# Will this change to a Trainium2 kernel pass its check?

The kernel runs 4 model parts in a row (deberta, vae, musicgen, opt350) on the 8 cores of one Trainium2 chip. It is written with Tile and Bass and kept as a source tree under src/, which a build step joins into one file. The check builds it, runs it in the instruction-level simulator with the race detector on, and compares the outputs with a reference. The source before the change passes.

## The change

~~~diff
--- a/src/common/arena.py
+++ b/src/common/arena.py
@@ -27,7 +27,8 @@
         self.serial = 0
     def sbuf(self, name, shape, dtype):
         base = name.split("#")[0]
-        return self.at(name, shape, dtype, self.offsets[base], self.sizes[base])
+        self.serial += 1
+        return self.at(f"{name}_{self.serial}", shape, dtype, self.offsets[base], self.sizes[base])
     def ring(self, name, slot, shape, dtype):
         size = mybir.dt.size(dtype) * _count(shape)
         size = -(-size // 32) * 32
--- a/src/common/consts.py
+++ b/src/common/consts.py
@@ -1,14 +1,15 @@
 import numpy as np
 from src.common.kit import ALU, BF16, CORES, F32, P, ds
 from src.common.stages import span
-HALF0, HALF1, LEFT, RIGHT, SELF, COLUMNS = 0, 1, 2, 10, 18, 26
+HALF0, HALF1, LOW, HIGH, COLUMNS = 0, 1, 2, 3, 4
 PLAN = [
     span("ident", 256, "start", "end"),
     span("flip", 256, "start", "d_attend"),
     span("flip32", 512, "start", "d_attend"),
     span("ident32", 512, "start", "end"),
     span("ones", 256, "start", "end"),
-    span("groups", 512, "start", "v_mix"),
+    span("groups", 32, "start", "v_mix"),
+    span("groupsT", 512, "start", "v_mix"),
     span("place", 4 * COLUMNS, "start", "end"),
     span("neghalf", 4 * 160, "start", "end"),
     span("zero", 2048, "end", "end"),
@@ -17,11 +18,8 @@
     t = np.zeros((CORES, P, COLUMNS), np.float32)
     for c in range(CORES):
         t[c, :, HALF0 + c % 2] = 1
-        t[c, :, SELF + c] = 1
-        if c:
-            t[c, :, LEFT + c - 1] = 1
-        if c + 1 < CORES:
-            t[c, :, RIGHT + c + 1] = 1
+        t[c, :, LOW] = c > 0
+        t[c, :, HIGH] = c + 1 < CORES
     return t
 class Consts:
     def __init__(self, kit):
@@ -29,15 +27,18 @@
         self.ident32 = kit.sb("ident32", [P], F32)
         self.ident = kit.sb("ident", [P], BF16)
         self.ones = kit.sb("ones", [P], BF16)
-        self.groups = kit.sb("groups", [P], F32)
+        self.to_group, self.from_group = kit.sb("groups", [8], F32), kit.sb("groupsT", [P], F32)
         self.place = kit.sb("place", [COLUMNS], F32)
         self.neghalf = kit.sb("neghalf", [160], F32)
         eye = nc.inline_tensor(np.eye(P, dtype=np.float32), name="eye")
-        block = nc.inline_tensor(np.kron(np.eye(P // 16), np.ones((16, 16))).astype(np.float32), name="blocks16")
+        member = np.kron(np.eye(P // 16), np.ones((16, 1))).astype(np.float32)
+        block, blockT = nc.inline_tensor(member, name="groups16"), nc.inline_tensor(member.T.copy(), name="groups16T")
         table = nc.inline_tensor(core_table(), name="core_table")
         nc.sync.dma_start(out=self.ident32[:], in_=eye[:, :])
         nc.scalar.dma_start(out=self.place[:], in_=table[ds(kit.pid, 1), :, :].rearrange("c p k -> (c p) k"))
-        nc.scalar.dma_start(out=self.groups[:], in_=block[:, :])
+        nc.gpsimd.dma_start(out=self.to_group[:], in_=block[:, :])
+        nc.gpsimd.dma_start(out=self.from_group[:8, :], in_=blockT[:, :])
+        self.inner = {"low": self.place[:, LOW : LOW + 1], "high": self.place[:, HIGH : HIGH + 1]}
         nc.vector.tensor_copy(self.ident[:], self.ident32[:])
         self.flip, flip32 = kit.sb("flip", [P], BF16), kit.sb("flip32", [P], F32)
         back = nc.inline_tensor(np.eye(P, dtype=np.float32)[::-1].copy(), name="flip")
--- a/src/common/exchange.py
+++ b/src/common/exchange.py
@@ -1,14 +1,43 @@
-from src.common.kit import GROUPS
+from concourse import mybir
+from concourse.replica_groups import get_cc_xor_peer_info
+from src.common.kit import BF16, CORES, GROUPS
+NODE = 128
+STORERS = (mybir.EngineType.Pool, mybir.EngineType.SP)
+def route(logical):
+    return get_cc_xor_peer_info(logical, logical % CORES)
 class Exchange:
     def __init__(self, kit):
         self.kit = kit
     def gather(self, dst, src, pattern):
-        self._send(dst, src, repeat=pattern)
+        self._send([(dst, src)], repeat=pattern)
+    def gather_all(self, pairs, pattern):
+        self._send(pairs, repeat=pattern)
     def scatter(self, dst, src, pattern):
-        self._send(dst, src, rearrange=pattern)
-    def _send(self, dst, src, **pattern):
-        with self.kit.tc.collective(replica_groups=GROUPS, shared_outs=[dst], sems=1) as cc:
+        self._send([(dst, src)], rearrange=pattern)
+    def _send(self, pairs, **pattern):
+        with self.kit.tc.collective(replica_groups=GROUPS, shared_outs=[d for d, _ in pairs], sems=1) as cc:
             (arrived,) = cc.sems
-            count = cc.remote_dma_broadcast_einops(dst, src, remote_sem=arrived, **pattern)
-            cc.wait_inc(arrived, count, acquire=[dst])
+            count = sum(cc.remote_dma_broadcast_einops(d, s, remote_sem=arrived, **pattern) for d, s in pairs)
+            cc.wait_inc(arrived, count, acquire=[d for d, _ in pairs])
+    def to_first(self, name, pieces):
+        kit = self.kit
+        inboxes = [kit.nc.dram_tensor(f"{name}_{i}", [CORES - 1, *rows.shape], BF16) for i, (rows, _) in enumerate(pieces)]
+        boxes = [box[:, :, :] for box in inboxes]
+        with kit.tc.collective(replica_groups=GROUPS, shared_outs=boxes, sems=1, stream=name) as cc:
+            (arrived,) = cc.sems
+            for arm in kit.tc.SwitchCoreId(STORERS, n=NODE):
+                rank = arm.logical % CORES
+                if rank:
+                    to = route(arm.logical)
+                    for box, (rows, _) in zip(inboxes, pieces):
+                        cc.remote_dma(box[rank - 1, :, :], rows, remote_sem=arrived, pid=to.peer_pid,
+                                      routing_id=to.peer_routing_id, dma_engine_mask=to.peer_dma_mask)
+                else:
+                    cc.wait_entry_barrier(synchronizes=boxes)
+                    queues = sum(bin(route(arm.logical + r).peer_dma_mask).count("1") for r in range(1, CORES))
+                    cc.wait_inc(arrived, queues * len(pieces), acquire=boxes)
+                    for box, (_, out) in zip(boxes, pieces):
+                        kit.nc.sync.dma_start(out=out[1:, :, :], in_=box)
+        for rows, out in pieces:
+            kit.nc.sync.dma_start(out=out[0, :, :], in_=rows)
 
--- a/src/common/kit.py
+++ b/src/common/kit.py
@@ -17,4 +17,7 @@
         if name not in self.kept:
             self.kept[name] = self.arena.sbuf(name, shape, dtype)
         return self.kept[name]
+    def new(self, name, shape, dtype=BF16):
+        self.kept[name] = self.arena.sbuf(name, shape, dtype)
+        return self.kept[name]
 
--- a/src/deberta/attend.py
+++ b/src/deberta/attend.py
@@ -11,6 +11,8 @@
 def run(kit):
     nc = kit.nc
     send, mixB = kit.sb("d_send", [8, c.OWN]), kit.sb("d_mixB", [4, c.OWN])
+    nc.gpsimd.memset(send[:], 0.0)
+    nc.gpsimd.memset(mixB[:], 0.0)
     kit.evac = Evac(kit, "va")
     for n, job in enumerate(jobs()):
         one(kit, n, *job)
@@ -18,11 +20,14 @@
     for half in (0, 1):
         nc.vector.tensor_scalar(out=send[rows, 4 * half : 4 * half + 4, :], in0=mixB[rows, :, :],
                                 scalar1=kit.consts.flag(half, rows), scalar2=None, op0=ALU.mult)
+    low, high, end = c.OWN_HEAD, c.OWN - c.EDGE, c.OWN
+    nc.vector.tensor_copy(send[:, 1:8, low : low + c.EDGE], send[:, 0:7, high - c.EDGE : high])
+    nc.vector.tensor_copy(send[:, 0:7, high:end], send[:, 1:8, low + c.EDGE : low + 2 * c.EDGE])
 def target(kit, rows, i):
     dst, first = (kit.sb("d_send", [8, c.OWN]), 2) if rows.start == 0 else (kit.sb("d_mixB", [4, c.OWN]), 1)
     if i < first:
         return dst[rows, 4 * i : 4 * i + 4, : c.OWN_HEAD]
-    return dst[rows, i - first, c.OWN_HEAD :]
+    return dst[rows, i - first, c.MAIN]
 def one(kit, n, rows, q, tile, skew, first, i):
     nc, ring, bank = kit.nc, kit.arena.ring, kit.arena.bank
     qT, kT, v = kit.kept[q], kit.kept["d_kT"], kit.kept["d_v"]
--- a/src/deberta/config.py
+++ b/src/deberta/config.py
@@ -1,7 +1,10 @@
 T, D, KT, HID, HT, E = 1280, 768, 6, 3072, 24, 64
 TILES = T // 128
 HEAD = 256
-OWN, OWN_HEAD = 160, 32
+OWN_HEAD, EDGE = 32, 2
+OWN = OWN_HEAD + EDGE + 128 + EDGE
+MAIN = slice(OWN_HEAD + EDGE, OWN - EDGE)
+WIDE = T + EDGE
 EPS = 1e-5
 SKEW_A = T + 9 * 128
 SKEW_B = T + 3 * 128
--- a/src/deberta/finish.py
+++ b/src/deberta/finish.py
@@ -9,14 +9,14 @@
     y0T = kit.sb("y0T", [c.KT, c.OWN])
     affine(kit, [y0T], v, par, "g_m", "b_m")
     rows = kit.sb("y0rows", [2, c.D])
-    for i, (at, n) in enumerate(((0, c.OWN_HEAD), (c.OWN_HEAD, P))):
-        acc = kit.arena.bank(2 + i, [c.KT, P], BF16, "y0")
+    for i, cols in enumerate((slice(0, c.OWN_HEAD), c.MAIN)):
+        n, acc = cols.stop - cols.start, kit.arena.bank(2 + i, [c.KT, P], BF16, "y0")
         for k in range(c.KT):
-            turn(kit, acc[:n, k, :], y0T[:, k, at : at + n])
+            turn(kit, acc[:n, k, :], y0T[:, k, cols])
         nc.scalar.copy(rows[:n, i, :], acc[:n, :, :].rearrange("p k c -> p (k c)"))
     out = kit.outs[0]
-    for i, n, at in ((0, c.OWN_HEAD, 0), (1, P, c.HEAD)):
-        full = nc.dram_tensor(f"y0_{i}", [8, n, c.D], BF16)
-        kit.exchange.gather(full[:, :, :], rows[:n, i, :], "R p c -> S R p c")
-        nc.sync.dma_start(out=out[at : at + 8 * n, :], in_=full[:, :, :].rearrange("r p c -> (r p) c"))
+    kit.exchange.to_first("y0", [
+        (rows[: c.OWN_HEAD, 0, :], out[: c.HEAD, :].rearrange("(r p) c -> r p c", r=8)),
+        (rows[:, 1, :], out[c.HEAD :, :].rearrange("(r p) c -> r p c", r=8)),
+    ])
 
--- a/src/deberta/plan.py
+++ b/src/deberta/plan.py
@@ -4,7 +4,7 @@
     span("d_rows", 256, "start", "d_finish"),
     span("d_cols", 4 * 63, "start", "d_finish"),
     span("d_x", 5 * 2 * c.D, "start", "d_tokens"),
-    span("d_xT", 2 * c.KT * c.T, "d_tokens", "d_project"),
+    span("d_xT", 2 * c.KT * c.WIDE, "d_tokens", "d_project"),
     span("d_wqkv", 3 * 2 * c.KT * 128, "start", "d_project"),
     span("d_own", 2 * c.KT * c.OWN, "d_project", "d_finish"),
     span("d_qT", 2 * c.T, "d_project", "d_attend"),
@@ -27,7 +27,7 @@
     span("d_wdn", 2 * c.HT * c.D, "start", "d_feed"),
     span("d_sum", 4 * c.KT * c.OWN, "d_merge", "d_finish"),
     span("d_sumb", 2 * c.KT * c.OWN, "d_merge", "d_finish"),
-    span("rstd", 4 * 160, "d_merge", "end"),
+    span("rstd", 4 * 192, "d_merge", "end"),
     span("d_x1", 2 * c.KT * c.OWN, "d_merge", "d_feed"),
     span("d_x1f", 4 * c.KT * c.OWN, "d_merge", "d_feed"),
     span("d_hid", 2 * c.HT * c.OWN, "d_feed", "d_feed"),
--- a/src/deberta/project.py
+++ b/src/deberta/project.py
@@ -5,7 +5,7 @@
 CHUNKS = ((0, 512), (512, 512), (1024, 256))
 def run(kit):
     nc, par = kit.nc, kit.d_params
-    w, xT = kit.sb("d_wqkv", [3, c.KT, P]), kit.sb("d_xT", [c.KT, c.T])
+    w, xT = kit.sb("d_wqkv", [3, c.KT, P]), kit.kept["d_xT"]
     kT, qT, v = kit.sb("d_kT", [c.T]), kit.sb("d_qT", [c.T]), kit.sb("d_v", [c.TILES, P])
     bank = 0
     for which, out in ((0, kT), (1, qT)):
@@ -29,7 +29,7 @@
     pick_half(kit, qT)
     own = kit.sb("d_own", [c.KT, c.OWN])
     nc.vector.tensor_copy(own[:, :, : c.OWN_HEAD], xT[:, :, ds(kit.pid * 32, 32)])
-    nc.vector.tensor_copy(own[:, :, c.OWN_HEAD :], xT[:, :, ds(kit.pid * 128 + c.HEAD, 128)])
+    nc.vector.tensor_copy(own[:, :, c.OWN_HEAD :], xT[:, :, ds(kit.pid * 128 + c.HEAD - c.EDGE, 128 + 2 * c.EDGE)])
 def backwards(ap):
     (part, (step, n)) = ap.ap
     return bass.AP(ap.tensor, ap.offset + (P - 1) * step, [part, [P * step, n // P], [-step, P]])
--- a/src/deberta/tokens.py
+++ b/src/deberta/tokens.py
@@ -3,7 +3,8 @@
 from src.deberta import config as c
 def run(kit):
     nc, x = kit.nc, kit.ins["deberta_x"]
-    xT = kit.sb("d_xT", [c.KT, c.T])
+    xT = kit.sb("d_xT", [c.KT, c.WIDE])
+    nc.gpsimd.memset(xT[:, :, c.T :], 0.0)
     evac = Evac(kit, "va")
     for i in range(c.TILES):
         rows = kit.arena.ring("d_x", i, [c.D], BF16)
--- a/src/musicgen/attend.py
+++ b/src/musicgen/attend.py
@@ -46,10 +46,9 @@
             chain(kit.nc, acc[:, m, :], [(kit.kept[w][:, r, at : at + P], every[:, r, :]) for r in range(8)])
         kit.nc.vector.tensor_tensor(out=x[:, half : half + 4, :], in0=acc[:], in1=x[:, half : half + 4, :], op=ALU.add)
 def take_in(kit):
-    x, every = kit.sb("m_x", [c.KT, P], F32), kit.kept["m_in"]
-    for r in (0, 1):
-        kit.nc.vector.tensor_copy(x[:, 0:4, 64 * r : 64 * r + 64], every[:, r, :, :])
-        kit.nc.scalar.copy(x[:, 4:8, 64 * r : 64 * r + 64], every[:, r, :, :])
+    x, odd = kit.sb("m_x", [c.KT, P], F32), kit.kept["y1odd"]
+    kit.nc.vector.tensor_copy(x[:, 0:4, :], odd[:])
+    kit.nc.scalar.copy(x[:, 4:8, :], odd[:])
 def self_attention(kit):
     nc = kit.nc
     take_in(kit)
--- a/src/musicgen/finish.py
+++ b/src/musicgen/finish.py
@@ -9,7 +9,5 @@
     rows, acc = kit.sb("y2rows", [P]), kit.arena.bank(2, [P], BF16, "y2")
     turn(kit, acc[:], y[:])
     nc.scalar.copy(rows[:], acc[:])
-    full = nc.dram_tensor("y2_all", [8, P, P], BF16)
-    kit.exchange.gather(full[:, :, :], rows[:], "R p c -> S R p c")
-    nc.sync.dma_start(out=kit.outs[2].rearrange("t (r c) -> r t c", r=8), in_=full[:, :, :])
+    kit.exchange.to_first("y2", [(rows[:], kit.outs[2].rearrange("t (r c) -> r t c", r=8))])
 
--- a/src/schedule.py
+++ b/src/schedule.py
@@ -43,7 +43,7 @@
             d_loads.early, d_tokens.run, d_loads.late, v_loads.params, m_loads.params, o_loads.params,
             d_project.run, d_attend.run, d_merge.run, v_loads.weights, d_feed.run, d_finish.run,
             m_loads.first, v_loads.turn_keys, v_conv.first, m_loads.second, m_loads.source, v_conv.second,
-            o_loads.first, v_mix.run, o_loads.second, o_loads.turn_cache, v_attend.run, v_finish.run,
+            o_loads.first, v_mix.run, o_loads.second, o_loads.turn_cache, v_attend.odd, v_attend.own, v_finish.run,
             o_loads.third, m_attend.self_attention, m_attend.cross_attention, m_feed.run, m_finish.run,
             o_attend.run, o_merge.run, o_feed.run, o_finish.run,
         ):
--- a/src/vae/attend.py
+++ b/src/vae/attend.py
@@ -9,17 +9,23 @@
 def add_columns(kit, out, acc, bias):
     for m in range(c.CT):
         kit.nc.vector.tensor_scalar(out=out[:, m, :], in0=acc[:, m, :], scalar1=kit.v_params.col(bias, m), scalar2=None, op0=ALU.add)
-def run(kit):
+def odd(kit):
+    cols = slice(1, 256, 2)
+    hT, x2all = kit.kept["v_hT"], kit.kept["v_x2all"]
+    run(kit, hT[:, :, cols], x2all[:].rearrange("p k r i -> p k (r i)")[:, :, cols], kit.sb("y1odd", [c.CT, P]))
+def own(kit):
+    run(kit, kit.kept["v_hq"], kit.kept["v_x2"], kit.sb("y1T", [c.CT, P]))
+def run(kit, hq, x2, y1T):
     nc, bank = kit.nc, kit.arena.bank
     w = {n: kit.kept[f"v_w{n}"] for n in ("q", "kT", "v", "o")}
-    hT, hq, hr = (kit.kept[f"v_{n}"] for n in ("hT", "hq", "hr"))
-    qT, qk = kit.sb("v_qT", [c.CT, P]), kit.sb("v_qk", [c.CT, P])
+    hT, hr = kit.kept["v_hT"], kit.kept["v_hr"]
+    qT, qk = kit.new("v_qT", [c.CT, P]), kit.new("v_qk", [c.CT, P])
     add_columns(kit, qT, square(kit, w["q"], hq, 0), "b_q")
     nc.scalar.copy(qk[:], square(kit, w["kT"], qT, 1)[:])
-    bk, row = kit.sb("v_bk", [128]), bank(0, [P], F32, "qbk")
+    bk, row = kit.new("v_bk", [128]), bank(0, [P], F32, "qbk")
     nc.vector.tensor_copy(bk[:, 0:4], kit.v_params.cols_of("b_k"))
     chain(nc, row[:1, :], [(bk[:, k : k + 1], qT[:, k, :]) for k in range(c.CT)])
-    qb = kit.sb("v_mixT", [c.CT, P])
+    qb = kit.new("v_mixT", [c.CT, P])
     nc.vector.tensor_copy(qb[:1, 0, :], row[:1, :])
     score = bank(2, [c.N], F32, "score")
     ones = kit.consts.ones
@@ -27,7 +33,7 @@
         pairs = [(qk[:, k, :], hT[:, k, at : at + 512]) for k in range(c.CT)]
         pairs += [(qb[:1, 0, :], ones[:1, 0:1].to_broadcast([1, 512]))]
         chain(nc, score[:, at : at + 512], pairs)
-    small, p, pT = kit.sb("v_small", [8], F32), kit.sb("v_p", [c.N]), kit.sb("v_pT", [8, P])
+    small, p, pT = kit.new("v_small", [8], F32), kit.new("v_p", [c.N]), kit.new("v_pT", [8, P])
     top, total = small[:, 0:1], small[:, 1:2]
     nc.vector.tensor_reduce(out=top, in_=score[:], axis=AxisX, op=ALU.max)
     nc.vector.tensor_scalar(out=top, in0=top, scalar1=-c.SCALE, scalar2=None, op0=ALU.mult)
@@ -39,14 +45,13 @@
         turn(kit, turned[:, t, :], p[:, t * P : t * P + P])
     nc.vector.tensor_copy(pT[:, 0:4, :], turned[:, 0:4, :])
     nc.scalar.copy(pT[:, 4:8, :], turned[:, 4:8, :])
-    ph, acc = kit.sb("v_ph", [c.CT, P]), bank(5, [c.CT, P], F32, "ph")
+    ph, acc = kit.new("v_ph", [c.CT, P]), bank(5, [c.CT, P], F32, "ph")
     for m in range(c.CT):
         chain(nc, acc[:, m, :], [(hr[:, t, m * P : m * P + P], pT[:, t, :]) for t in range(8)])
     nc.scalar.copy(ph[:], acc[:])
-    mix = kit.sb("v_mixT#2", [c.CT, P])
+    mix = kit.new("v_mixT", [c.CT, P])
     add_columns(kit, mix, square(kit, w["v"], ph, 0), "b_v")
     acc = square(kit, w["o"], mix, 1)
-    x2, y1T = kit.kept["v_x2"], kit.sb("y1T", [c.CT, P])
     for m in range(c.CT):
         nc.vector.scalar_tensor_tensor(out=y1T[:, m, :], in0=acc[:, m, :], scalar=kit.v_params.col("b_o", m), in1=x2[:, m, :], op0=ALU.add, op1=ALU.add)
 
--- a/src/vae/config.py
+++ b/src/vae/config.py
@@ -2,4 +2,7 @@
 EPS = 1e-6
 SCALE = 0.044194174
 SHARE = 16 * 8
+GROUPS = 8
+FIRST = slice(34, 162)
+WIDE = slice(32, 164)
 
--- a/src/vae/conv.py
+++ b/src/vae/conv.py
@@ -1,35 +1,31 @@
 from src.common.kit import ALU, F32, P
 from src.common.pe import chain
 from src.vae import config as c
-from src.vae.group import edges, scale_shift, silu_wide, statistics
+from src.vae.group import scale_shift, silu_wide, statistics
 def spread(kit, x):
-    pay = statistics(kit, x)
-    edges(kit, x)
-    every = kit.sb("v_all", [8, c.CT, 4], F32)
-    kit.exchange.gather(every[:], pay[:], "R p c i -> S p R c i")
+    pay, every = statistics(kit, x), kit.sb("v_all", [8, c.CT, 2], F32)
+    kit.exchange.gather(every[: c.GROUPS], pay[: c.GROUPS], "R p c i -> S p R c i")
     return every
-def taps(kit, h, w, m, bank):
-    acc = kit.arena.bank(bank, [P], F32, "conv")
-    chain(kit.nc, acc[:], [(w[:, j, k, m * P : m * P + P], h[:, k, j : j + P]) for k in range(c.CT) for j in range(c.TAPS)])
+def taps(kit, h, w, m, n, bank):
+    acc = kit.arena.bank(bank, [n], F32, "conv")
+    chain(kit.nc, acc[:], [(w[:, j, k, m * P : m * P + P], h[:, k, j : j + n]) for k in range(c.CT) for j in range(c.TAPS)])
     return acc
 def first(kit):
-    nc, par = kit.nc, kit.v_params
-    x = kit.kept["y0T"][:, 0 : c.CT, 32:160]
-    every = spread(kit, x)
-    h = silu_wide(kit, x, every, *scale_shift(kit, every, "g_r1", "b_r1"))
-    y = kit.sb("v_y", [c.CT, P], F32)
+    nc, par, x = kit.nc, kit.v_params, kit.kept["y0T"][:, 0 : c.CT, :]
+    every = spread(kit, x[:, :, c.FIRST])
+    h = silu_wide(kit, x[:, :, c.WIDE], *scale_shift(kit, every, "g_r1", "b_r1"), 2)
+    y = kit.sb("v_y", [c.CT, 130], F32)
     for m in range(c.CT):
-        acc = taps(kit, h, kit.kept["v_w1"], m, 1 + m)
+        acc = taps(kit, h, kit.kept["v_w1"], m, 130, 1 + m)
         nc.vector.tensor_scalar(out=y[:, m, :], in0=acc[:], scalar1=par.col("b_c1c", m), scalar2=par.col("time", m), op0=ALU.add, op1=ALU.add)
 def second(kit):
-    nc, par = kit.nc, kit.v_params
-    y = kit.kept["v_y"]
-    every = spread(kit, y[:])
-    h = silu_wide(kit, y, every, *scale_shift(kit, every, "g_r2", "b_r2"))
+    nc, par, y = kit.nc, kit.v_params, kit.kept["v_y"]
+    every = spread(kit, y[:, :, 1:129])
+    h = silu_wide(kit, y, *scale_shift(kit, every, "g_r2", "b_r2"), 1)
     x, x2, x2b = kit.kept["y0T"], kit.sb("v_x2", [c.CT, P], F32), kit.sb("v_x2b", [c.CT, P])
     for m in range(c.CT):
-        acc = taps(kit, h, kit.kept["v_w2"], m, 1 + m)
-        nc.vector.scalar_tensor_tensor(out=x2[:, m, :], in0=acc[:], scalar=par.col("b_c2c", m), in1=x[:, m, 32:160], op0=ALU.add, op1=ALU.add)
+        acc = taps(kit, h, kit.kept["v_w2"], m, P, 1 + m)
+        nc.vector.scalar_tensor_tensor(out=x2[:, m, :], in0=acc[:], scalar=par.col("b_c2c", m), in1=x[:, m, c.FIRST], op0=ALU.add, op1=ALU.add)
         last = nc.scalar.copy(x2b[:, m, :], x2[:, m, :])
     kit.tables.ln_exp(last)
 
--- a/src/vae/finish.py
+++ b/src/vae/finish.py
@@ -2,15 +2,9 @@
 from src.common.pe import turn
 from src.vae import config as c
 def run(kit):
-    nc, y1T = kit.nc, kit.kept["y1T"]
-    odd, every = kit.sb("y1odd", [c.CT, 64]), kit.sb("m_in", [8, c.CT, 64])
-    nc.vector.tensor_copy(odd[:], y1T[:, :, 1::2])
-    kit.exchange.gather(every[:], odd[:], "R p c i -> S p R c i")
-    rows, acc = kit.sb("y1rows", [c.C]), kit.arena.bank(2, [c.CT, P], BF16, "y1")
+    y1T, rows, acc = kit.kept["y1T"], kit.sb("y1rows", [c.C]), kit.arena.bank(2, [c.CT, P], BF16, "y1")
     for k in range(c.CT):
         turn(kit, acc[:, k, :], y1T[:, k, :])
-    nc.scalar.copy(rows[:], acc[:].rearrange("p k c -> p (k c)"))
-    full = nc.dram_tensor("y1_all", [8, P, c.C], BF16)
-    kit.exchange.gather(full[:, :, :], rows[:], "R p c -> S R p c")
-    nc.sync.dma_start(out=kit.outs[1][:, :], in_=full[:, :, :].rearrange("r p c -> (r p) c"))
+    kit.nc.scalar.copy(rows[:], acc[:].rearrange("p k c -> p (k c)"))
+    kit.exchange.to_first("y1", [(rows[:], kit.outs[1].rearrange("(r p) c -> r p c", r=8))])
 
--- a/src/vae/group.py
+++ b/src/vae/group.py
@@ -1,25 +1,24 @@
-from src.common.consts import LEFT, RIGHT, rsqrt
-from src.common.kit import ACT, ALU, AxisX, BF16, F32, P
+from src.common.consts import rsqrt
+from src.common.kit import ACT, ALU, F32
 from src.vae import config as c
 def statistics(kit, x):
     nc = kit.nc
-    st, mv, pay = kit.sb("v_stat", [c.CT, 6], F32), kit.sb("v_mv", [c.CT, 2], F32), kit.sb("v_pay", [c.CT, 4], F32)
+    st, mv, pay = kit.sb("v_stat", [c.CT, 6], F32), kit.sb("v_mv", [c.CT, 2], F32), kit.sb("v_pay", [c.CT, 2], F32)
     for k in range(c.CT):
         nc.vector.bn_stats(out=st[:, k, :], in_=x[:, k, :])
         nc.vector.bn_aggr(out=mv[:, k, :], in_=st[:, k, :])
-    nc.vector.tensor_copy(pay[:, :, 0:1], mv[:, :, 0:1])
-    nc.vector.tensor_tensor(out=pay[:, :, 1:2], in0=mv[:, :, 0:1], in1=mv[:, :, 0:1], op=ALU.mult)
-    nc.vector.tensor_tensor(out=pay[:, :, 1:2], in0=pay[:, :, 1:2], in1=mv[:, :, 1:2], op=ALU.add)
+    sq = kit.sb("v_norm", [8, c.CT], F32)
+    nc.vector.tensor_tensor(out=sq[:, 0, :], in0=mv[:, :, 0], in1=mv[:, :, 0], op=ALU.mult)
+    nc.vector.tensor_tensor(out=mv[:, :, 1], in0=sq[:, 0, :], in1=mv[:, :, 1], op=ALU.add)
+    acc = kit.arena.bank(0, [c.CT, 2], F32, "gsum")
+    nc.tensor.matmul(acc[: c.GROUPS], lhsT=kit.consts.to_group[:, : c.GROUPS], rhs=mv[:], start=True, stop=True)
+    nc.vector.tensor_copy(pay[: c.GROUPS], acc[: c.GROUPS])
     return pay
-def edges(kit, x):
-    pay = kit.kept["v_pay"]
-    kit.nc.scalar.copy(pay[:, :, 2:3], x[:, :, 0:1])
-    kit.nc.scalar.copy(pay[:, :, 3:4], x[:, :, 127:128])
 def scale_shift(kit, every, gain, bias):
     nc, par = kit.nc, kit.v_params
     acc = kit.arena.bank(0, [c.CT, 2], F32, "gn")
     for r in range(8):
-        nc.tensor.matmul(acc[:], lhsT=kit.consts.groups[:], rhs=every[:, r, :, 0:2], start=r == 0, stop=r == 7)
+        nc.tensor.matmul(acc[:], lhsT=kit.consts.from_group[: c.GROUPS, :], rhs=every[: c.GROUPS, r, :, :], start=r == 0, stop=r == 7)
     t = kit.sb("v_norm", [8, c.CT], F32)
     mean, sq, var, scale, shift = (t[:, i, :] for i in range(5))
     nc.vector.tensor_scalar(out=mean, in0=acc[:, :, 0], scalar1=1.0 / c.SHARE, scalar2=None, op0=ALU.mult)
@@ -31,17 +30,12 @@
     nc.vector.tensor_tensor(out=sq, in0=mean, in1=scale, op=ALU.mult)
     nc.vector.tensor_tensor(out=shift, in0=par.cols_of(bias), in1=sq, op=ALU.subtract)
     return scale, shift
-def silu_wide(kit, x, every, scale, shift):
-    nc, place = kit.nc, kit.consts.place
-    h, edge, pick = kit.sb("v_h", [c.CT, 130]), kit.sb("v_edge", [c.CT, 8, 2]), kit.sb("v_pick", [c.CT, 8], F32)
+def silu_wide(kit, x, scale, shift, edge):
+    nc, n = kit.nc, x.shape[-1]
+    h = kit.sb("v_h", [c.CT, 132])
     for k in range(c.CT):
-        args = dict(func=ACT.Silu, scale=scale[:, k : k + 1], bias=shift[:, k : k + 1])
-        nc.scalar.activation(out=edge[:, k, :, :], in_=every[:, :, k, 2:4], **args)
-        nc.scalar.activation(out=h[:, k, 1:129], in_=x[:, k, :], **args)
-    for which, column, at in ((1, LEFT, 0), (0, RIGHT, 129)):
-        hot = place[:, column : column + 8].unsqueeze(1).to_broadcast([P, c.CT, 8])
-        nc.vector.tensor_tensor(out=pick[:], in0=edge[:, :, :, which], in1=hot, op=ALU.mult)
-        with nc.allow_low_precision("one term is not zero"):
-            nc.vector.tensor_reduce(out=h[:, :, at], in_=pick[:], axis=AxisX, op=ALU.add)
+        nc.scalar.activation(out=h[:, k, :n], in_=x[:, k, :], func=ACT.Silu, scale=scale[:, k : k + 1], bias=shift[:, k : k + 1])
+    for cols, flag in ((h[:, :, 0:edge], "low"), (h[:, :, n - edge : n], "high")):
+        nc.vector.tensor_scalar(out=cols, in0=cols, scalar1=kit.consts.inner[flag], scalar2=None, op0=ALU.mult)
     return h
 
--- a/src/vae/mix.py
+++ b/src/vae/mix.py
@@ -7,7 +7,7 @@
     x2, x2b = kit.kept["v_x2"], kit.kept["v_x2b"]
     pay, every = statistics(kit, x2[:]), kit.kept["v_all"]
     xall = kit.sb("v_x2all", [c.CT, 8, P])
-    kit.exchange.gather(every[:], pay[:], "R p c i -> S p R c i")
+    kit.exchange.gather(every[: c.GROUPS], pay[: c.GROUPS], "R p c i -> S p R c i")
     kit.exchange.gather(xall[:], x2b[:], "R p c i -> S p c R i")
     scale, shift = scale_shift(kit, every, "g_at", "b_at")
     hT, hq, hr = kit.sb("v_hT", [c.CT, c.N]), kit.sb("v_hq", [c.CT, P]), kit.sb("v_hr", [8, c.C])
--- a/src/vae/plan.py
+++ b/src/vae/plan.py
@@ -13,16 +13,14 @@
     span("v_wo", W, "d_feed", "v_attend"),
     span("v_stat", 4 * 4 * 6, "v_conv1", "v_mix"),
     span("v_mv", 4 * 4 * 2, "v_conv1", "v_mix"),
-    span("v_pay", 4 * 16, "v_conv1", "v_mix"),
-    span("v_all", 4 * 128, "v_conv1", "v_mix"),
+    span("v_pay", 4 * 8, "v_conv1", "v_mix"),
+    span("v_all", 4 * 64, "v_conv1", "v_mix"),
     span("v_norm", 4 * 64, "v_conv1", "v_mix"),
-    span("v_edge", 2 * 4 * 16, "v_conv1", "v_mix"),
-    span("v_pick", 4 * 4 * 8, "v_conv1", "v_mix"),
-    span("v_h", 2 * 4 * 130, "v_conv1", "v_conv2"),
-    span("v_y", 4 * c.C, "v_conv1", "v_conv2"),
+    span("v_h", 2 * 4 * 132, "v_conv1", "v_conv2"),
+    span("v_y", 4 * 4 * 130, "v_conv1", "v_conv2"),
     span("v_x2", 4 * c.C, "v_conv2", "v_finish"),
     span("v_x2b", 2 * c.C, "v_conv2", "v_mix"),
-    span("v_x2all", 8 * 2 * c.C, "v_mix", "v_mix"),
+    span("v_x2all", 8 * 2 * c.C, "v_mix", "v_attend"),
     span("v_hT", 8 * 2 * c.C, "v_mix", "v_attend"),
     span("v_hq", 2 * c.C, "v_mix", "v_attend"),
     span("v_hr", 8 * 2 * c.C, "v_mix", "v_attend"),
@@ -35,8 +33,7 @@
     span("v_ph", 2 * c.C, "v_attend", "v_attend"),
     span("v_mixT", 2 * c.C, "v_attend", "v_attend"),
     span("y1T", 2 * c.C, "v_attend", "v_finish"),
+    span("y1odd", 2 * c.C, "v_attend", "m_self"),
     span("y1rows", 2 * c.C, "v_finish", "m_self"),
-    span("y1odd", 2 * 4 * 64, "v_finish", "v_finish"),
-    span("m_in", 2 * 8 * 4 * 64, "v_finish", "v_finish"),
 ]
 
~~~

## Review

Nothing has been looked at yet; the change reworks output sending, the VAE halo, the arena names and the attention that now runs twice. In src/common/arena.py tiles get their places. How does the arena turn a name into an address, and does the name of a tile carry any ordering?

~~~text
$ cat -n src/common/arena.py | sed -n '1,47p'
1	from concourse import mybir
2	from src.common.kit import P
3	SBUF_BYTES = 186 * 1024
4	BANK = 2048
5	ALIGN = 64
6	def place(entries, capacity=SBUF_BYTES):
7	    offsets, done = {}, []
8	    for name, size, first, last in sorted(entries, key=lambda e: (-e[1] * (e[3] - e[2] + 1), e[0])):
9	        size = -(-size // ALIGN) * ALIGN
10	        at = 0
11	        for o, s in sorted((o, s) for o, s, f, l in done if f <= last and first <= l):
12	            if at + size <= o:
13	                break
14	            at = max(at, o + s)
15	        if at + size > capacity:
16	            raise ValueError(f"arena: {name} ({size} bytes, stages {first} to {last}) ends at {at + size}")
17	        offsets[name] = at
18	        done.append((at, size, first, last))
19	    return offsets
20	class Arena:
21	    def __init__(self, tc, stack, entries):
22	        self.sizes = {e[0]: e[1] for e in entries}
23	        assert len(self.sizes) == len(entries), "arena: a name is planned twice"
24	        self.offsets = place(entries)
25	        self.pool = stack.enter_context(tc.sbuf_pool(name="arena", bufs=1))
26	        self.banks = stack.enter_context(tc.psum_pool(name="banks", bufs=1))
27	        self.serial = 0
28	    def sbuf(self, name, shape, dtype):
29	        base = name.split("#")[0]
30	        return self.at(name, shape, dtype, self.offsets[base], self.sizes[base])
31	    def ring(self, name, slot, shape, dtype):
32	        size = mybir.dt.size(dtype) * _count(shape)
33	        size = -(-size // 32) * 32
34	        slots = self.sizes[name] // size
35	        self.serial += 1
36	        return self.at(f"{name}_{self.serial}", shape, dtype, self.offsets[name] + slot % slots * size, size)
37	    def at(self, name, shape, dtype, offset, size):
38	        assert mybir.dt.size(dtype) * _count(shape) <= size, (name, shape, size)
39	        return self.pool.tile([P, *shape], dtype, name=name.replace("#", "_"), offset=offset)
40	    def bank(self, bank, shape, dtype, name="acc"):
41	        self.serial += 1
42	        return self.banks.tile([P, *shape], dtype, name=f"{name}_{self.serial}", offset=bank * BANK)
43	def _count(shape):
44	    n = 1
45	    for x in shape:
46	        n *= x
47	    return n
~~~

The arena places each planned name at a fixed offset with tiles taken from pool arena. The change also edits src/schedule.py. In what order do the stages run, and how are stages, spans and cores set up there?

~~~text
$ cat -n src/schedule.py | sed -n '1,50p'
1	from contextlib import ExitStack
2	from src.common import consts
3	from src.common.arena import Arena
4	from src.common.exchange import Exchange
5	from src.common.kit import Kit
6	from src.common.stream import Stream
7	from src.common.tables import Tables
8	from src.deberta import attend as d_attend
9	from src.deberta import feed as d_feed
10	from src.deberta import finish as d_finish
11	from src.deberta import loads as d_loads
12	from src.deberta import merge as d_merge
13	from src.deberta import plan as d_plan
14	from src.deberta import project as d_project
15	from src.deberta import tokens as d_tokens
16	from src.musicgen import attend as m_attend
17	from src.musicgen import feed as m_feed
18	from src.musicgen import finish as m_finish
19	from src.musicgen import loads as m_loads
20	from src.musicgen import plan as m_plan
21	from src.opt350 import attend as o_attend
22	from src.opt350 import feed as o_feed
23	from src.opt350 import finish as o_finish
24	from src.opt350 import loads as o_loads
25	from src.opt350 import merge as o_merge
26	from src.opt350 import plan as o_plan
27	from src.vae import attend as v_attend
28	from src.vae import conv as v_conv
29	from src.vae import finish as v_finish
30	from src.vae import loads as v_loads
31	from src.vae import mix as v_mix
32	from src.vae import plan as v_plan
33	def run(tc, ins, outs):
34	    with ExitStack() as stack:
35	        kit = Kit(tc, ins, outs)
36	        kit.pid = tc.nc.partition_id()
37	        kit.arena = Arena(tc, stack, consts.PLAN + d_plan.PLAN + v_plan.PLAN + m_plan.PLAN + o_plan.PLAN)
38	        kit.stream, kit.exchange = Stream(kit), Exchange(kit)
39	        kit.tables = Tables(kit)
40	        kit.tables.ln_exp()
41	        kit.consts = consts.Consts(kit)
42	        for step in (
43	            d_loads.early, d_tokens.run, d_loads.late, v_loads.params, m_loads.params, o_loads.params,
44	            d_project.run, d_attend.run, d_merge.run, v_loads.weights, d_feed.run, d_finish.run,
45	            m_loads.first, v_loads.turn_keys, v_conv.first, m_loads.second, m_loads.source, v_conv.second,
46	            o_loads.first, v_mix.run, o_loads.second, o_loads.turn_cache, v_attend.run, v_finish.run,
47	            o_loads.third, m_attend.self_attention, m_attend.cross_attention, m_feed.run, m_finish.run,
48	            o_attend.run, o_merge.run, o_feed.run, o_finish.run,
49	        ):
50	            step(kit)
~~~

The schedule showed the order of the steps, and v_conv.second reads y0T. How does src/common/stages.py number the stages that span uses?

~~~text
$ cat -n src/common/stages.py | sed -n '1,9p'
1	ORDER = (
2	    "start", "d_tokens", "d_project", "d_attend", "d_merge", "d_feed", "d_finish",
3	    "v_conv1", "v_conv2", "v_mix", "v_attend", "v_finish",
4	    "m_self", "m_cross", "m_feed", "m_finish",
5	    "o_attend", "o_merge", "o_feed", "o_finish", "end",
6	)
7	INDEX = {name: i for i, name in enumerate(ORDER)}
8	def span(name, size, first, last):
9	    return (name, size, INDEX[first], INDEX[last])
~~~

Stages showed v_conv1 as 7 and v_conv2 as 8. What are all the spans of the deberta plan, as terms of the placement?

~~~text
$ cat -n src/deberta/plan.py | sed -n '1,36p'
1	from src.common.stages import span
2	from src.deberta import config as c
3	PLAN = [
4	    span("d_rows", 256, "start", "d_finish"),
5	    span("d_cols", 4 * 63, "start", "d_finish"),
6	    span("d_x", 5 * 2 * c.D, "start", "d_tokens"),
7	    span("d_xT", 2 * c.KT * c.T, "d_tokens", "d_project"),
8	    span("d_wqkv", 3 * 2 * c.KT * 128, "start", "d_project"),
9	    span("d_own", 2 * c.KT * c.OWN, "d_project", "d_finish"),
10	    span("d_qT", 2 * c.T, "d_project", "d_attend"),
11	    span("d_qB", 2 * 640, "d_project", "d_attend"),
12	    span("d_kT", 2 * c.T, "d_project", "d_attend"),
13	    span("d_v", 2 * c.T, "d_project", "d_attend"),
14	    span("d_skewA", 2 * c.SKEW_A, "start", "d_attend"),
15	    span("d_skewB", 2 * c.SKEW_B, "start", "d_attend"),
16	    span("d_skewB0", 2 * c.T, "start", "d_attend"),
17	    span("d_s", 3 * 4 * c.T, "d_attend", "d_attend"),
18	    span("d_p", 3 * 2 * c.T, "d_attend", "d_attend"),
19	    span("d_pT", 3 * 2 * c.T, "d_attend", "d_attend"),
20	    span("d_small", 64 * 32, "d_attend", "d_attend"),
21	    span("d_mix", 4 * 256, "d_attend", "d_attend"),
22	    span("d_mixB", 2 * 4 * c.OWN, "d_attend", "d_attend"),
23	    span("d_send", 2 * 8 * c.OWN, "d_attend", "d_merge"),
24	    span("d_recv", 2 * 8 * c.OWN, "d_merge", "d_merge"),
25	    span("d_wo", 2 * 8 * c.D, "start", "d_merge"),
26	    span("d_wup", 2 * c.KT * c.HID, "start", "d_feed"),
27	    span("d_wdn", 2 * c.HT * c.D, "start", "d_feed"),
28	    span("d_sum", 4 * c.KT * c.OWN, "d_merge", "d_finish"),
29	    span("d_sumb", 2 * c.KT * c.OWN, "d_merge", "d_finish"),
30	    span("rstd", 4 * 160, "d_merge", "end"),
31	    span("d_x1", 2 * c.KT * c.OWN, "d_merge", "d_feed"),
32	    span("d_x1f", 4 * c.KT * c.OWN, "d_merge", "d_feed"),
33	    span("d_hid", 2 * c.HT * c.OWN, "d_feed", "d_feed"),
34	    span("y0T", 2 * c.KT * c.OWN, "d_finish", "v_conv1"),
35	    span("y0rows", 2 * 2 * c.D, "d_finish", "v_conv1"),
36	]
~~~

src/deberta/plan.py line 34 gives y0T the last stage v_conv1, so y0T (6 to 7) is planned to end before v_conv.second reads it. The change shortens v_pay and v_all, drops v_edge and v_pick and lengthens v_x2all. What are all the spans of src/vae/plan.py, as terms of the placement?

~~~text
$ cat -n src/vae/plan.py | sed -n '1,41p'
1	from src.common.stages import span
2	from src.vae import config as c
3	W = 2 * c.CT * c.C
4	PLAN = [
5	    span("v_rows", 256, "d_tokens", "v_finish"),
6	    span("v_cols", 4 * 52, "d_tokens", "v_finish"),
7	    span("v_w1", c.TAPS * W, "d_feed", "v_conv1"),
8	    span("v_w2", c.TAPS * W, "d_feed", "v_conv2"),
9	    span("v_wq", W, "d_feed", "v_attend"),
10	    span("v_wk", W, "d_feed", "v_conv1"),
11	    span("v_wkT", W, "d_feed", "v_attend"),
12	    span("v_wv", W, "d_feed", "v_attend"),
13	    span("v_wo", W, "d_feed", "v_attend"),
14	    span("v_stat", 4 * 4 * 6, "v_conv1", "v_mix"),
15	    span("v_mv", 4 * 4 * 2, "v_conv1", "v_mix"),
16	    span("v_pay", 4 * 16, "v_conv1", "v_mix"),
17	    span("v_all", 4 * 128, "v_conv1", "v_mix"),
18	    span("v_norm", 4 * 64, "v_conv1", "v_mix"),
19	    span("v_edge", 2 * 4 * 16, "v_conv1", "v_mix"),
20	    span("v_pick", 4 * 4 * 8, "v_conv1", "v_mix"),
21	    span("v_h", 2 * 4 * 130, "v_conv1", "v_conv2"),
22	    span("v_y", 4 * c.C, "v_conv1", "v_conv2"),
23	    span("v_x2", 4 * c.C, "v_conv2", "v_finish"),
24	    span("v_x2b", 2 * c.C, "v_conv2", "v_mix"),
25	    span("v_x2all", 8 * 2 * c.C, "v_mix", "v_mix"),
26	    span("v_hT", 8 * 2 * c.C, "v_mix", "v_attend"),
27	    span("v_hq", 2 * c.C, "v_mix", "v_attend"),
28	    span("v_hr", 8 * 2 * c.C, "v_mix", "v_attend"),
29	    span("v_qT", 2 * c.C, "v_attend", "v_attend"),
30	    span("v_qk", 2 * c.C, "v_attend", "v_attend"),
31	    span("v_bk", 256, "v_attend", "v_attend"),
32	    span("v_small", 4 * 8, "v_attend", "v_attend"),
33	    span("v_p", 2 * c.N, "v_attend", "v_attend"),
34	    span("v_pT", 2 * c.N, "v_attend", "v_attend"),
35	    span("v_ph", 2 * c.C, "v_attend", "v_attend"),
36	    span("v_mixT", 2 * c.C, "v_attend", "v_attend"),
37	    span("y1T", 2 * c.C, "v_attend", "v_finish"),
38	    span("y1rows", 2 * c.C, "v_finish", "m_self"),
39	    span("y1odd", 2 * 4 * 64, "v_finish", "v_finish"),
40	    span("m_in", 2 * 8 * 4 * 64, "v_finish", "v_finish"),
41	]
~~~

Deberta and VAE spans are only part of the one placement in Arena. Which spans does the musicgen plan add, with which sizes and stages?

~~~text
$ grep -rnE 'span\(|^W|^[A-Z]+ = |^[A-Z].* = ' src/musicgen
src/musicgen/config.py:1:T, D, KT, MEM, MT, HID = 128, 1024, 8, 768, 6, 512
src/musicgen/config.py:2:EPS = 1e-5
src/musicgen/config.py:3:MASKED = -(2.0 ** 100)
src/musicgen/plan.py:3:HEADS = 2 * c.KT * 128
src/musicgen/plan.py:4:PLAN = [
src/musicgen/plan.py:5:    span("m_rows", 256, "d_tokens", "m_feed"),
src/musicgen/plan.py:6:    span("m_cols", 4 * 48, "d_tokens", "m_feed"),
src/musicgen/plan.py:7:    span("m_mask", 512, "v_conv1", "m_self"),
src/musicgen/plan.py:8:    span("m_wq", HEADS, "v_conv1", "m_self"),
src/musicgen/plan.py:9:    span("m_wk", HEADS, "v_conv1", "m_self"),
src/musicgen/plan.py:10:    span("m_wv", HEADS, "v_conv1", "m_self"),
src/musicgen/plan.py:11:    span("m_wo", 2 * c.KT * c.D, "v_conv1", "m_self"),
src/musicgen/plan.py:12:    span("m_wcq", HEADS, "v_conv1", "m_cross"),
src/musicgen/plan.py:13:    span("m_wck", 2 * c.MT * 128, "v_conv1", "v_conv2"),
src/musicgen/plan.py:14:    span("m_wcv", 2 * c.MT * 128, "v_conv1", "v_conv2"),
src/musicgen/plan.py:15:    span("m_mem", 2 * c.MEM, "v_conv1", "v_conv2"),
src/musicgen/plan.py:16:    span("m_memT", 2 * c.MEM, "v_conv1", "v_conv2"),
src/musicgen/plan.py:17:    span("m_ckT", 256, "v_conv2", "m_cross"),
src/musicgen/plan.py:18:    span("m_cv", 256, "v_conv2", "m_cross"),
src/musicgen/plan.py:19:    span("m_wco", 2 * c.KT * c.D, "v_conv2", "m_cross"),
src/musicgen/plan.py:20:    span("m_wup", 2 * c.KT * c.HID, "v_conv2", "m_feed"),
src/musicgen/plan.py:21:    span("m_wdn", 2 * 32 * 128, "v_conv2", "m_feed"),
src/musicgen/plan.py:22:    span("m_x", 4 * c.D, "m_self", "m_feed"),
src/musicgen/plan.py:23:    span("m_z", 4 * c.D, "m_self", "m_feed"),
src/musicgen/plan.py:24:    span("m_zb", 2 * c.D, "m_self", "m_feed"),
src/musicgen/plan.py:25:    span("m_h", 2 * c.D, "m_self", "m_feed"),
src/musicgen/plan.py:26:    span("m_qT", 256, "m_self", "m_cross"),
src/musicgen/plan.py:27:    span("m_kT", 256, "m_self", "m_self"),
src/musicgen/plan.py:28:    span("m_v", 256, "m_self", "m_self"),
src/musicgen/plan.py:29:    span("m_s", 2 * 512, "m_self", "m_cross"),
src/musicgen/plan.py:30:    span("m_p", 2 * 256, "m_self", "m_cross"),
src/musicgen/plan.py:31:    span("m_pT", 2 * 256, "m_self", "m_cross"),
src/musicgen/plan.py:32:    span("m_small", 32, "m_self", "m_cross"),
src/musicgen/plan.py:33:    span("m_mix", 256, "m_self", "m_cross"),
src/musicgen/plan.py:34:    span("m_all", 8 * 256, "m_self", "m_cross"),
src/musicgen/plan.py:35:    span("m_hid", 4 * 256, "m_feed", "m_feed"),
src/musicgen/plan.py:36:    span("m_hidall", 8 * 4 * 256, "m_feed", "m_feed"),
src/musicgen/plan.py:37:    span("y2T", 256, "m_feed", "m_finish"),
src/musicgen/plan.py:38:    span("y2rows", 256, "m_finish", "o_attend"),
src/musicgen/plan.py:39:    span("o_in", 2 * 8 * 24, "m_finish", "o_merge"),
(41 lines in all)
~~~

Hazards named so far: y0T overlapped by a tile of stage v_conv2, scratch tiles renewed by kit.new, source rows and inboxes of to_first, and its counts. Where in lib/concourse are tc.collective, wait_entry_barrier, remote_dma, SwitchCoreId and the xor peer information declared?

~~~text
$ grep -rnE 'def (wait_entry_barrier|collective|SwitchCoreId|switch_core_id|remote_dma|wait_inc|remote_dma_broadcast_einops|get_cc_xor_peer_info|_split_dma|broadcast_count)\b|class .*Collective' lib/concourse
(library or docs, not printed)
~~~

The lib grep pointed to tile.py lines 1108 and 1200 for remote_dma and wait_entry_barrier. What does remote_dma require of the source tile, its completion and the entry barrier?

~~~text
$ cat -n lib/concourse/tile.py | sed -n '1108,1187p'
(library or docs, not printed)
~~~

The grep pointed to tile.py line 1200 for wait_entry_barrier and the read before it covers remote_dma. Which engine waits for the entry barrier?

~~~text
$ cat -n lib/concourse/tile.py | sed -n '1188,1262p'
(library or docs, not printed)
~~~

tile.py line 603 opens the collective class. What does it say of slots, streams, barriers and source release?

~~~text
$ cat -n lib/concourse/tile.py | sed -n '603,682p'
(library or docs, not printed)
~~~

The class text is asked just before, and the grep pointed to tile.py line 727 for wait_inc. Which engine waits, what does the announced count mean across arms, and what may acquire name?

~~~text
$ cat -n lib/concourse/tile.py | sed -n '683,762p'
(library or docs, not printed)
~~~

wait_inc by default makes later readers of the acquired buffers wait, and a send without local_sem gets a tracked completion. Each rank now writes 32 bytes per partition of v_all on 8 partitions, instead of 64 bytes per partition on 128, and wait_inc mentioned an SBUF write block. Odd columns of v_hT and v_x2all now feed the attention on each core. In src/vae/mix.py, in which order do v_x2all and v_hT hold the positions, and are both filled for all ranks?

~~~text
$ cat -n src/vae/mix.py | sed -n '1,23p'
1	from src.common.kit import ALU, BF16, F32, P
2	from src.common.pe import Evac, turn
3	from src.vae import config as c
4	from src.vae.group import scale_shift, statistics
5	def run(kit):
6	    nc = kit.nc
7	    x2, x2b = kit.kept["v_x2"], kit.kept["v_x2b"]
8	    pay, every = statistics(kit, x2[:]), kit.kept["v_all"]
9	    xall = kit.sb("v_x2all", [c.CT, 8, P])
10	    kit.exchange.gather(every[:], pay[:], "R p c i -> S p R c i")
11	    kit.exchange.gather(xall[:], x2b[:], "R p c i -> S p c R i")
12	    scale, shift = scale_shift(kit, every, "g_at", "b_at")
13	    hT, hq, hr = kit.sb("v_hT", [c.CT, c.N]), kit.sb("v_hq", [c.CT, P]), kit.sb("v_hr", [8, c.C])
14	    for k in range(c.CT):
15	        args = dict(scalar1=scale[:, k : k + 1], scalar2=shift[:, k : k + 1], op0=ALU.mult, op1=ALU.add)
16	        nc.vector.tensor_scalar(out=hq[:, k, :], in0=x2[:, k, :], **args)
17	        nc.vector.tensor_scalar(out=hT[:, k, :], in0=xall[:, k, :, :].rearrange("p r i -> p (r i)"), **args)
18	    evac = Evac(kit, "va")
19	    for t in range(8):
20	        acc = kit.arena.bank(6 + t % 2, [c.CT, P], BF16, "hr")
21	        for k in range(c.CT):
22	            turn(kit, acc[:, k, :], hT[:, k, t * P : t * P + P])
23	        evac.copy(hr[:, t, :], acc[:].rearrange("p k c -> p (k c)"))
~~~

mix.py lines 9 to 17 show v_x2all and v_hT filled for all ranks in rank order. Which cores' outputs are compared, the send encoding for 8 partitions and the write block size stay open. Does the changed kernel pass the build, the race detector and the comparison?

## Verdict

1. The change replaces edge exchange by a two-column halo, computes the odd VAE columns on each core, and sends y0, y1 and y2 to rank 0 only.
2. Memory: arena.py lines 6 to 19 sort by size times duration. y0T ends at v_conv1 in its plan but v_conv.second reads it. Worked through with the new sizes, y0rows lies at 0 to 3072, v_y at 3072 to 5184, y0T at 5184 to 7168; m_wco starts at 16384, and v_x2b takes 0 to 1024. Nothing worked out at v_conv2 covers y0T.
3. v_x2b does reuse y0rows; tile.py lines 1119 to 1123 say that, unless local_sem is given, Tile picks the completion semaphore that frees the send's source; to_first gives none.
4. Counts: tile.py lines 756 to 759 allow different totals per arm, and lines 610 to 627 make later ready signals wait for a reused slot. Each sender waits for the entry barrier with its first send, rank 0 through wait_entry_barrier.
5. Halo: the end, 7 * 128 + 254 + 132 = 1282, equals WIDE; unset edges are zeroed and masked.
6. mix.py lines 9 to 17 keep rank order, so columns 1, 3 to 255 match the old m_in. v_x2all and y1odd have extended spans.
7. Open: 32-byte pieces of v_all on 8 partitions, renewal of scratch by kit.new, and the compared cores. The heaviest, rank 0 alone holding the outputs, likely matches the check.

Forecast: passes.

## The check

~~~text
tile_stack_deberta_vae_musicgen_opt350.py: 43 modules, 1209 lines
Relative error of output 0 in the simulator: 2.821e-03
Relative error of output 1 in the simulator: 3.862e-03
Relative error of output 2 in the simulator: 4.682e-03
Relative error of output 3 in the simulator: 1.025e-02
1 passed
~~~

## What the pass rests on

The run passed with relative errors of 2.821e-03 to 1.025e-02, so the open points of the trace did not fire here. Where in src/common/exchange.py do the count, the acquire and the SP stores of to_first stand now?

~~~text
$ cat -n src/common/exchange.py | sed -n '1,43p'
1	from concourse import mybir
2	from concourse.replica_groups import get_cc_xor_peer_info
3	from src.common.kit import BF16, CORES, GROUPS
4	NODE = 128
5	STORERS = (mybir.EngineType.Pool, mybir.EngineType.SP)
6	def route(logical):
7	    return get_cc_xor_peer_info(logical, logical % CORES)
8	class Exchange:
9	    def __init__(self, kit):
10	        self.kit = kit
11	    def gather(self, dst, src, pattern):
12	        self._send([(dst, src)], repeat=pattern)
13	    def gather_all(self, pairs, pattern):
14	        self._send(pairs, repeat=pattern)
15	    def scatter(self, dst, src, pattern):
16	        self._send([(dst, src)], rearrange=pattern)
17	    def _send(self, pairs, **pattern):
18	        with self.kit.tc.collective(replica_groups=GROUPS, shared_outs=[d for d, _ in pairs], sems=1) as cc:
19	            (arrived,) = cc.sems
20	            count = sum(cc.remote_dma_broadcast_einops(d, s, remote_sem=arrived, **pattern) for d, s in pairs)
21	            cc.wait_inc(arrived, count, acquire=[d for d, _ in pairs])
22	    def to_first(self, name, pieces):
23	        kit = self.kit
24	        inboxes = [kit.nc.dram_tensor(f"{name}_{i}", [CORES - 1, *rows.shape], BF16) for i, (rows, _) in enumerate(pieces)]
25	        boxes = [box[:, :, :] for box in inboxes]
26	        with kit.tc.collective(replica_groups=GROUPS, shared_outs=boxes, sems=1, stream=name) as cc:
27	            (arrived,) = cc.sems
28	            for arm in kit.tc.SwitchCoreId(STORERS, n=NODE):
29	                rank = arm.logical % CORES
30	                if rank:
31	                    to = route(arm.logical)
32	                    for box, (rows, _) in zip(inboxes, pieces):
33	                        cc.remote_dma(box[rank - 1, :, :], rows, remote_sem=arrived, pid=to.peer_pid,
34	                                      routing_id=to.peer_routing_id, dma_engine_mask=to.peer_dma_mask)
35	                else:
36	                    cc.wait_entry_barrier(synchronizes=boxes)
37	                    queues = sum(bin(route(arm.logical + r).peer_dma_mask).count("1") for r in range(1, CORES))
38	                    cc.wait_inc(arrived, queues * len(pieces), acquire=boxes)
39	                    for box, (_, out) in zip(boxes, pieces):
40	                        kit.nc.sync.dma_start(out=out[1:, :, :], in_=box)
41	        for rows, out in pieces:
42	            kit.nc.sync.dma_start(out=out[0, :, :], in_=rows)
~~~

The lines of to_first come from the read beside this one. tile.py line 762 broke off in the text on wait_inc, found by the earlier grep for its definition at 727. What does the rest say of a wait without a buffer and of which instructions wait for arrivals?

~~~text
$ cat -n lib/concourse/tile.py | sed -n '760,839p'
(library or docs, not printed)
~~~

tile.py lines 760 to 806 show that wait_inc takes the announced sum as given, and lines 40 and 42 of exchange.py store from boxes and rows on SP. Line 38 multiplies by the number of pieces, which is two for y0. Does the check name a race on core 0 when the arrivals of the second piece go uncounted?

Line 38 of src/common/exchange.py announces queues * len(pieces), so the first core reads its inboxes only after the increments of all pieces. For y0, which has two pieces, announcing queues alone lets the wait be met by different mixes of increments that reach this count: a sender's second piece adds as much as its first. The stores at line 40 could then read rows that have not landed. The kernel should fail on core 0, worker 1, with the race detector refusing a wait that different increments can meet.

~~~diff
--- a/src/common/exchange.py
+++ b/src/common/exchange.py
@@ -35,7 +35,7 @@
                 else:
                     cc.wait_entry_barrier(synchronizes=boxes)
                     queues = sum(bin(route(arm.logical + r).peer_dma_mask).count("1") for r in range(1, CORES))
-                    cc.wait_inc(arrived, queues * len(pieces), acquire=boxes)
+                    cc.wait_inc(arrived, queues, acquire=boxes)
                     for box, (_, out) in zip(boxes, pieces):
                         kit.nc.sync.dma_start(out=out[1:, :, :], in_=box)
         for rows, out in pieces:
~~~

The build passes; in the run worker 1 likely stops with SemaphoreRace on the collective slot of y0, because half of the increments meet the wait. A RaceCondition on an y0 inbox is the less likely outcome.

~~~text
tile_stack_deberta_vae_musicgen_opt350.py: 43 modules, 1209 lines
E   concourse.bass_interp.WorkerRaceCondition: Worker process crashed during simulation: 1 (exit code 1)
E   Worker 1 raised bass_rust.SemaphoreRace: SP (I-8560) waits for semaphore $102 collective_1_88 >= 80, which can be met by core 1 (I-1628) (incremented it to 16), core 1 (I-1629) (incremented it to 32), core 5 (I-1622) (incremented it to 40), core 2 (I-1630) (incremented it to 56), core 4 (I-1620) (incremented it to 64), core 5 (I-1623) (incremented it to 72), core 2 (I-1631) (incremented it to 88) and also by core 5 (I-1623) (incremented it to 72), core 2 (I-1631) (incremented it to 88), core 4 (I-1621) (incremented it to 96), core 3 (I-1632) (incremented it to 112), core 3 (I-1633) (incremented it to 128), core 7 (I-1618) (incremented it to 136), core 7 (I-1619) (incremented it to 144): on hardware the wait may pass after either.
1 failed
~~~

## Why

In src/common/exchange.py, to_first sends both pieces of y0 on the one semaphore arrived; line 38 announces queues * len(pieces) with acquire=boxes, and the SP stores of line 40 read those boxes. With this count the changed kernel passed. With queues alone, worker 1 raised SemaphoreRace: SP waited for collective_1_88 >= 80, which different sets of increments could meet. One listed set holds two increments each from cores 1, 2 and 5 and none from cores 3, 6 or 7. This bears out the count for y0 only; no run isolates the halo, the arena placement or the tiles renewed by kit.new. In these runs, waits that counted all the sends on their slot held, and the y0 wait that counted one piece of two failed.

Read before the verdict: src/common/arena.py:1-47, src/schedule.py:1-50, src/common/stages.py:1-9, src/deberta/plan.py:1-36, src/vae/plan.py:1-41, lib/concourse/tile.py:1108-1187, lib/concourse/tile.py:1188-1262, lib/concourse/tile.py:603-682, lib/concourse/tile.py:683-762, src/vae/mix.py:1-23.
